# Will this change to a Trainium2 kernel pass its check?

The kernel runs 3 model parts in a row (tinystar, lstm, stablelm) on the 8 cores of one Trainium2 chip. It is written with Tile and Bass and kept as a source tree under src/, which a build step joins into one file. The check builds it, runs it in the instruction-level simulator with the race detector on, and compares the outputs with a reference. The source before the change passes.

## The change

~~~diff
--- a/src/duet.py
+++ b/src/duet.py
@@ -44,8 +44,8 @@
         return piece
     def stored(self, *tensors):
         return lambda s: s.hold(s.dve, s.stated + 1, *tensors)
-    def own_inputs(self, s):
-        project.own_columns(s, self.c, self.ls, s.dve)
+    def own_inputs(self, i):
+        return lambda s: project.own_columns(s, self.c, self.ls, s.dve, i)
     def own_rows(self, *steps):
         def piece(s):
             for i, n in enumerate(steps):
@@ -83,17 +83,17 @@
     def turned_mix(self, half):
         return lambda s: self.decode.turn(s, half)
     def ahead(self):
-        return {0: {FORGET: (self.warm(6),)}, 2: {FORGET: (self.own_rows(1),), IN: (self.first_rows(1),)}, 5: {FORGET: (self.weigh(1),)},
+        return {0: {FORGET: (self.warm(3),)}, 2: {FORGET: (self.own_rows(1),), IN: (self.first_rows(1),)}, 5: {FORGET: (self.weigh(1),)},
                 7: {FORGET: (self.taken(1),), CELL: (self.total(0), self.total(1)), OUT: (self.turned_mix(0), self.turned_mix(1))}}
     def turned(self, s):
         heads.turned(s, self.arena, self.c, self.sl)
     def pieces(self):
         low, high, y0, y1 = (0, 1), (2, 3), list(self.outputs.y0.values()), self.outputs.y1
         return (
-            (self.second_drive, self.pump(2), self.drive(1, low), self.turn(6)),
-            (self.drive(1, high), self.own_inputs, self.pump(2), self.drive(2, low), self.own_rows(0), self.first_rows(0), self.warm(3, 7), self.decode.prepare,
+            (self.second_drive, self.pump(2), self.warm(4), self.turn(9)),
+            (self.own_inputs(0), self.pump(2), self.drive(1, low + high), self.own_rows(0), self.first_rows(0), self.drive(2, low), self.decode.prepare,
              self.turn(3), self.stored(y0[0])),
-            (self.pump(3), self.drive(2, high), self.drive(3, low + high), self.warm(4, 7), self.turn(3)),
+            (self.pump(3), self.drive(2, high), self.drive(3, low + high), self.warm(4, 7), self.own_inputs(1), self.fold(1), self.own_inputs(2)),
             (self.pump(2), self.turned, self.fold(2), self.qkv(0), self.qkv(1), self.rotate, self.stored(y0[1])),
             (self.own_columns, self.pump(2), self.queries, self.scores(0), self.pump(1), self.rows(0), self.new_scores, self.scores(1), self.weigh(0),
              self.rows(1)),
@@ -110,7 +110,8 @@
         mixes = [lambda h=h: self.exchange.gather(sl.mixall[h][:].rearrange("p r u b -> p r (u b)"), sl.mixt[h][:].rearrange("p u b -> p (u b)"))
                  for h in range(2)]
         ahead = {2: [lambda: self.exchange.gather(sl.x[:], ls.first[:])], 7: mixes}
-        behind = (first(0), first(1) + store(0), [], first(2) + store(1), first(3, 0), first(4) + store(2, 3), first(5) + store(4),
+        inputs = lambda i: [lambda: start.send_inputs(ls, self.exchange, i)]
+        behind = (inputs(1) + first(0), inputs(2) + first(1) + store(0), [], first(2) + store(1), first(3, 0), first(4) + store(2, 3), first(5) + store(4),
                   self.rows_sent(1) + store(5) + [lambda i=i: out.store_rows(i, act=True) for i in range(2)])
         return [(ahead.get(n, []), b) for n, b in enumerate(behind)]
     def rows_sent(self, *pairs):
@@ -118,13 +119,12 @@
     def run(self, outputs):
         self.outputs = outputs
         lanes, arena, c, ls, sl, ahead = self.lanes, self.arena, self.c, self.ls, self.sl, self.ahead()
-        start.send_inputs(ls, self.exchange)
+        start.send_inputs(ls, self.exchange, 0)
         with Section(lanes, "start_state") as s:
             start.start_state(s, arena, c, ls)
             for n in (1, 2):
                 heads.shift(s, arena, c, sl, n, 1 + n)
             c.table(s, Act.Exp)
-            heads.fold(s, sl, 1)
         for n, (pieces, sends) in enumerate(zip(self.pieces(), self.sends())):
             steps.run(lanes, arena, c, ls, n, self.stream, self.exchange, pieces, sends, ahead.get(n, {}))
             if n == 2:
--- a/src/lstm/cell.py
+++ b/src/lstm/cell.py
@@ -1,5 +1,5 @@
 from src.common.types import P, Act, Alu
-from src.lstm.config import CELL, FORGET, FT, IN, KT, OUT, SEQS
+from src.lstm.config import CELL, FORGET, FT, IN, KT, OUT, SEQS, sent
 PAIR = (0, 1, 0, 2)
 ORDER = (FORGET, IN, CELL, OUT)
 def gate(arena, i, t, q):
@@ -21,7 +21,7 @@
                 last = nc.tensor.matmul(out, lhsT=p.w_in[:, k, q * P:(q + 1) * P], rhs=p.inputs(2 * i + t, k), start=i > 0 and q == IN and k == 0,
                                         stop=False, skip_group_check=True)
     s.pe.mark(last)
-    s.done(s.pe, p.w_in, *(p.xt[min(2 * i + t, 1)] for t in steps), arena.pairs[PAIR[i]])
+    s.done(s.pe, p.w_in, *(p.xt[sent(2 * i + t)[0]] for t in steps), arena.pairs[PAIR[i]])
 def back(s, arena, p, i, t, q, state):
     for k in range(KT):
         last = s.lanes.nc.tensor.matmul(gate(arena, i, t, q), lhsT=p.w_back[:, k, q * P:(q + 1) * P], rhs=state[:, k, :],
--- a/src/lstm/config.py
+++ b/src/lstm/config.py
@@ -3,5 +3,10 @@
 FT = 6
 FIRST_I, PER = 32, 12
 IN, FORGET, CELL, OUT = range(4)
-AHEAD = (1, STEPS - 1)
+AHEAD = (2, 4, 2)
+def sent(n):
+    i = 0
+    while n >= AHEAD[i]:
+        n, i = n - AHEAD[i], i + 1
+    return i, n
 
--- a/src/lstm/plan.py
+++ b/src/lstm/plan.py
@@ -1,10 +1,10 @@
 from src.common.types import BF16, F32, P
 from src.common.norm import STATS
-from src.lstm.config import AHEAD, FT, HID, KT, PER, SEQS, STEPS
+from src.lstm.config import AHEAD, FT, HID, KT, PER, SEQS, STEPS, sent
 class Plan:
     def inputs(self, n, k):
-        src = self.xt[0] if n == 0 else self.xt[1]
-        return src[:].rearrange("p r (n f b) -> p n f r b", f=FT, b=PER)[:, max(n - 1, 0), k]
+        i, at = sent(n)
+        return self.xt[i][:].rearrange("p r (n f b) -> p n f r b", f=FT, b=PER)[:, at, k]
     def __init__(self, arena):
         early = arena.region("act", skip=3072)
         self.xt = [early.take(f"ls_xt{i}", [P, 8, n * FT * PER], BF16) for i, n in enumerate(AHEAD)]
@@ -12,7 +12,11 @@
         self.state = [act.take(f"ls_state{i}", [P, KT, SEQS], BF16) for i in range(STEPS)]
         h0t = act.at
         self.h0t = act.take("ls_h0t", [P, KT, SEQS], BF16)
-        self.xown = arena.place("ls_xown", [P, STEPS, SEQS], BF16, h0t)
+        at = h0t
+        self.xown = []
+        for i, n in enumerate(AHEAD):
+            self.xown.append(arena.place(f"ls_xown{i}", [P, n, SEQS], BF16, at))
+            at += n * SEQS * 2
         act = arena.region("act", skip=36 * 1024)
         self.send = [act.take(f"ls_send{i}", [P, SEQS], BF16) for i in range(2)]
         self.cell = [act.take(f"ls_cell{i}", [P, SEQS], F32) for i in range(2)]
--- a/src/lstm/project.py
+++ b/src/lstm/project.py
@@ -2,27 +2,31 @@
 from src.common import moves
 from src.common.norm import beside, features
 from src.common.types import P
-from src.lstm.config import AHEAD, FT, KT, PER, SEQS
+from src.lstm.config import FT, KT, PER, SEQS, sent
 FIRST = (slice(0, SEQS), slice(SEQS, P))
-def own_columns(s, c, p, lane):
+def own_columns(s, c, p, lane, i):
     copy = s.lanes.nc.scalar.copy if lane is s.act else s.lanes.nc.vector.tensor_copy
-    for i, n in enumerate(AHEAD):
-        src = p.xt[i][:].rearrange("p r (n f b) -> p n f r b", f=FT, b=PER)[:, :, bass.ds(c.pid % FT, 1)]
-        out = p.xown[:, i:i + n, :].rearrange("p n (f r b) -> p n f r b", f=1, r=8)
-        lane.mark(copy(out, src))
-    lane.mark(copy(p.natural[:].rearrange("p (b r) -> p r b", r=8), c.ident[0:SEQS, 0:SEQS].rearrange("p (r b) -> p r b", r=8)))
-    s.give(p.xown.name, lane)
-    s.hand(lane, p.xown, p.natural)
-    s.done(lane, c.ident, *p.xt)
+    src = p.xt[i][:].rearrange("p r (n f b) -> p n f r b", f=FT, b=PER)[:, :, bass.ds(c.pid % FT, 1)]
+    out = p.xown[i][:].rearrange("p n (f r b) -> p n f r b", f=1, r=8)
+    lane.mark(copy(out, src))
+    s.give(p.xown[i].name, lane)
+    s.hand(lane, p.xown[i])
+    s.done(lane, p.xt[i])
+    if i == 0:
+        lane.mark(copy(p.natural[:].rearrange("p (b r) -> p r b", r=8), c.ident[0:SEQS, 0:SEQS].rearrange("p (r b) -> p r b", r=8)))
+        s.give(p.natural.name, lane)
+        s.hand(lane, p.natural)
+        s.done(lane, c.ident)
 def rows(s, arena, c, p, n, bank, lane):
     nc, (y1, t) = s.lanes.nc, p.rows(n)
     ps = arena.bank(bank)[0:SEQS, 0:P]
-    s.claim(s.pe, bank, p.xown.name)
+    i, at = sent(n)
+    s.claim(s.pe, bank, p.xown[i].name)
     for k in range(KT):
         nc.tensor.matmul(ps, lhsT=p.state[n][:, k, :], rhs=p.w_own[:, k, :], start=k == 0, stop=False)
-    nc.tensor.matmul(ps, lhsT=p.xown[:, n, :], rhs=c.ident[:], start=False, stop=False)
+    nc.tensor.matmul(ps, lhsT=p.xown[i][:, at, :], rhs=c.ident[:], start=False, stop=False)
     k = s.pe.mark(nc.tensor.matmul(ps, lhsT=c.ones[:, 0:SEQS], rhs=p.b_out[:], start=False, stop=True))
-    s.done(s.pe, p.w_own, p.state[n], p.xown, p.b_out, c.ident, c.ones, arena.pairs[bank // 2])
+    s.done(s.pe, p.w_own, p.state[n], p.xown[i], p.b_out, c.ident, c.ones, arena.pairs[bank // 2])
     k = moves.copy_after(s, lane, y1[:, t, :], ps, (s.pe, k))
     s.give(bank, lane, k)
     s.give(("rows", n), lane, k)
@@ -31,7 +35,7 @@
 def first_rows(s, arena, p, n, bank):
     nc, part = s.lanes.nc, FIRST[n]
     ps = arena.bank(bank)[part, 0:P]
-    s.claim(s.pe, bank, ("rows", n))
+    s.claim(s.pe, bank, ("rows", n), p.natural.name)
     n = s.pe.mark(nc.tensor.matmul(ps, lhsT=p.natural[:, 0:part.stop - part.start], rhs=p.y1[0][:, n, :], start=True, stop=True))
     out = p.first[part, :]
     s.give(bank, s.dve, moves.copy_after(s, s.dve, features(out), ps, (s.pe, n)))
--- a/src/lstm/start.py
+++ b/src/lstm/start.py
@@ -15,11 +15,9 @@
     for lane, _ in ready:
         s.done(lane, p.y0)
     s.done(s.pe, p.y0, c.ident, arena.pairs[3])
-def send_inputs(p, exchange):
-    first = 0
-    for xt, n in zip(p.xt, AHEAD):
-        exchange.gather(xt[:], p.xsend[:, first:first + n].rearrange("p n f b -> p (n f b)"))
-        first += n
+def send_inputs(p, exchange, i):
+    first, n = sum(AHEAD[:i]), AHEAD[i]
+    exchange.gather(p.xt[i][:], p.xsend[:, first:first + n].rearrange("p n f b -> p (n f b)"))
 def start_state(s, arena, c, p):
     nc = s.lanes.nc
     ps = arena.bank16(4)
--- a/src/schedule.py
+++ b/src/schedule.py
@@ -6,7 +6,7 @@
 from src.duet import Duet, Early
 from src.outputs import Outputs
 from src.lstm import load as lstm_load
-from src.lstm.config import STEPS
+from src.lstm.config import AHEAD, STEPS
 from src.lstm.plan import Plan as LstmPlan
 from src.stablelm import load as stablelm_load
 from src.stablelm.keys import Keys
@@ -14,7 +14,7 @@
 from src.tinystar import layers as tinystar
 from src.tinystar import load as tinystar_load
 from src.tinystar.plan import Plan as TinystarPlan
-SENDS = 2 + 2 * 2 + 2 + STEPS + 6 + 1 + STEPS // 2 + 1 + 2 + 2 + 1
+SENDS = 2 + 2 * 2 + len(AHEAD) + STEPS + 6 + 1 + STEPS // 2 + 1 + 2 + 2 + 1
 DMAS = RING + 5
 def all_loads(ins, c, ts, ls, sl):
     first, second = tinystar_load.loads(ins, ts, 0), tinystar_load.loads(ins, ts, 1)
~~~

## Review

The diff splits ls_xt and ls_xown in three, moves the gathers of shares 1 and 2 into the steps of src/duet.py, and moves fold(1) out of start_state. What do the unchanged parts of src/duet.py call for each piece, in what order, and which steps read the second and third share of inputs?

~~~text
$ cat -n src/duet.py | sed -n '1,80p'
1	from src.common import norm
2	from src.common.order import Section
3	from src.common.types import Act
4	from src.common.warm import warm
5	from src.lstm import cell, project, start, steps
6	from src.lstm.config import CELL, FORGET, IN, OUT
7	from src.stablelm import attend, heads, load, output
8	class Early:
9	    def __init__(self, lanes, arena, c, ls, sl, keys, ins, vectors):
10	        self.arena, self.c, self.ls, self.sl, self.keys, self.ins, self.lane = arena, c, ls, sl, keys, ins, vectors
11	    def vectors(self, s):
12	        load.small(s, self.ins, self.sl, self.lane)
13	    def columns(self, s):
14	        load.columns(s, self.arena, self.c, self.sl, 4)
15	    def hidden(self, s):
16	        self.keys.turn(s, 20)
17	    def wait(self, s):
18	        heads.shift(s, self.arena, self.c, self.sl, 0, 4)
19	        heads.fold(s, self.sl, 0)
20	    def hand_over(self, s, ready):
21	        start.turned(s, self.arena, self.c, self.ls, ready)
22	class Duet:
23	    def __init__(self, lanes, arena, c, ls, sl, keys, stream, exchange):
24	        self.lanes, self.arena, self.c, self.ls, self.sl, self.stream, self.exchange = lanes, arena, c, ls, sl, stream, exchange
25	        self.keys, self.decode, self.own = keys, attend.Decode(lanes.nc, arena, c, sl), lanes.dma()
26	    def turn(self, n):
27	        return lambda s: self.keys.turn(s, n)
28	    def pump(self, n, behind=False):
29	        def piece(s):
30	            if behind:
31	                s.sp.wait(s.dve, s.dve.n)
32	            self.stream.pump(s, n, 2)
33	        return piece
34	    def drive(self, i, quarters, step=(0, 1)):
35	        return lambda s: cell.drive(s, self.arena, self.ls, i, quarters, step)
36	    def second_drive(self, s):
37	        self.drive(0, range(4), (1,))(s)
38	    def fold(self, n):
39	        return lambda s: heads.fold(s, self.sl, n)
40	    def warm(self, n, bank=5):
41	        def piece(s):
42	            warm(s, self.arena, bank, self.c.ident[:], self.ls.w_back[:, 0, :], n)
43	            s.done(s.pe, self.c.ident)
44	        return piece
45	    def stored(self, *tensors):
46	        return lambda s: s.hold(s.dve, s.stated + 1, *tensors)
47	    def own_inputs(self, s):
48	        project.own_columns(s, self.c, self.ls, s.dve)
49	    def own_rows(self, *steps):
50	        def piece(s):
51	            for i, n in enumerate(steps):
52	                project.rows(s, self.arena, self.c, self.ls, n, 7 - i % 2, s.dve if i % 2 else s.act)
53	        return piece
54	    def first_rows(self, n):
55	        return lambda s: project.first_rows(s, self.arena, self.ls, n, 6)
56	    def own_columns(self, s):
57	        load.own_input(s, self.c, self.sl, self.own)
58	    def qkv(self, part):
59	        return lambda s: heads.project(s, self.arena, self.c, self.sl, part)
60	    def rotate(self, s):
61	        heads.rotate(s, self.sl)
62	    def queries(self, s):
63	        heads.spread(s, self.arena, self.c, self.sl, self.decode)
64	    def new_scores(self, s):
65	        heads.new_scores(s, self.arena, self.sl)
66	    def scores(self, g):
67	        return lambda s: self.decode.scores(s, g)
68	    def rows(self, *groups):
69	        return lambda s: self.decode.rows(s, *groups)
70	    def weigh(self, g):
71	        return lambda s: self.decode.weigh(s, g)
72	    def spread(self, g):
73	        return lambda s: self.decode.spread(s, g)
74	    def mixed(self, g):
75	        return lambda s: self.decode.mix(s, g)
76	    def taken(self, half):
77	        def piece(s):
78	            self.decode.take(s, 2 * half)
79	            self.decode.take(s, 2 * half + 1)
80	        return piece
~~~

Lines 36-53 show second_drive projecting i=0, t=1, and own_rows(*steps) alternating banks 7 and 6 with act first. Which order do pieces(), sends() and run() give the gathers, projections and own_inputs, and what runs after steps.run?

~~~text
$ cat -n src/duet.py | sed -n '80,150p'
80	        return piece
81	    def total(self, half):
82	        return lambda s: self.decode.total(s, half)
83	    def turned_mix(self, half):
84	        return lambda s: self.decode.turn(s, half)
85	    def ahead(self):
86	        return {0: {FORGET: (self.warm(6),)}, 2: {FORGET: (self.own_rows(1),), IN: (self.first_rows(1),)}, 5: {FORGET: (self.weigh(1),)},
87	                7: {FORGET: (self.taken(1),), CELL: (self.total(0), self.total(1)), OUT: (self.turned_mix(0), self.turned_mix(1))}}
88	    def turned(self, s):
89	        heads.turned(s, self.arena, self.c, self.sl)
90	    def pieces(self):
91	        low, high, y0, y1 = (0, 1), (2, 3), list(self.outputs.y0.values()), self.outputs.y1
92	        return (
93	            (self.second_drive, self.pump(2), self.drive(1, low), self.turn(6)),
94	            (self.drive(1, high), self.own_inputs, self.pump(2), self.drive(2, low), self.own_rows(0), self.first_rows(0), self.warm(3, 7), self.decode.prepare,
95	             self.turn(3), self.stored(y0[0])),
96	            (self.pump(3), self.drive(2, high), self.drive(3, low + high), self.warm(4, 7), self.turn(3)),
97	            (self.pump(2), self.turned, self.fold(2), self.qkv(0), self.qkv(1), self.rotate, self.stored(y0[1])),
98	            (self.own_columns, self.pump(2), self.queries, self.scores(0), self.pump(1), self.rows(0), self.new_scores, self.scores(1), self.weigh(0),
99	             self.rows(1)),
100	            (self.pump(2), self.scores(2), self.scores(3), self.rows(2), self.spread(0), self.rows(3), self.weigh(2), self.qkv(2), self.mixed(0), self.weigh(3),
101	             self.spread(1), self.stored(*y0[2:4])),
102	            (self.pump(3), self.mixed(1), self.spread(2), self.own_rows(3), self.spread(3), self.mixed(2), self.taken(0), self.decode.new_share, self.mixed(3),
103	             self.stored(y0[4])),
104	            (self.own_rows(2, 4, 5, 6), self.stored(y0[5], y1[0])),
105	        )
106	    def sends(self):
107	        ls, sl, out = self.ls, self.sl, self.outputs
108	        first = lambda n, *rows: [lambda: self.exchange.to_first(*(out.rows(ls, i) for i in rows), kept=[out.tokens(ls, n)])]
109	        store = lambda *ns: [lambda: out.store_tokens(*ns)]
110	        mixes = [lambda h=h: self.exchange.gather(sl.mixall[h][:].rearrange("p r u b -> p r (u b)"), sl.mixt[h][:].rearrange("p u b -> p (u b)"))
111	                 for h in range(2)]
112	        ahead = {2: [lambda: self.exchange.gather(sl.x[:], ls.first[:])], 7: mixes}
113	        behind = (first(0), first(1) + store(0), [], first(2) + store(1), first(3, 0), first(4) + store(2, 3), first(5) + store(4),
114	                  self.rows_sent(1) + store(5) + [lambda i=i: out.store_rows(i, act=True) for i in range(2)])
115	        return [(ahead.get(n, []), b) for n, b in enumerate(behind)]
116	    def rows_sent(self, *pairs):
117	        return [lambda: self.exchange.to_first(*(self.outputs.rows(self.ls, i) for i in pairs))]
118	    def run(self, outputs):
119	        self.outputs = outputs
120	        lanes, arena, c, ls, sl, ahead = self.lanes, self.arena, self.c, self.ls, self.sl, self.ahead()
121	        start.send_inputs(ls, self.exchange)
122	        with Section(lanes, "start_state") as s:
123	            start.start_state(s, arena, c, ls)
124	            for n in (1, 2):
125	                heads.shift(s, arena, c, sl, n, 1 + n)
126	            c.table(s, Act.Exp)
127	            heads.fold(s, sl, 1)
128	        for n, (pieces, sends) in enumerate(zip(self.pieces(), self.sends())):
129	            steps.run(lanes, arena, c, ls, n, self.stream, self.exchange, pieces, sends, ahead.get(n, {}))
130	            if n == 2:
131	                with Section(lanes, "statistics") as s:
132	                    heads.statistics(s, sl)
133	                norm.power(lanes, c, sl, self.exchange.cc.last_trigger)
134	                with Section(lanes, "centre") as s:
135	                    heads.centre(s, sl)
136	        for half in range(2):
137	            output.run(lanes, arena, sl, half)
138	        with Section(lanes, "rows") as s:
139	            self.own_rows(7)(s)
140	        rows = [outputs.rows(ls, *at) for at in ((2,), (3, 0), (3, 1))]
141	        last = [(sl.y2all[half][part], sl.y2[half][part], lambda r, half=half, part=part: sl.y2all[half][part, r, :], range(8))
142	                for half, part in enumerate((slice(0, 64), slice(64, 128)))]
143	        self.exchange.to_first(*rows[:2], *last, rows[2], settle=ls.y0[:])
144	        for at in ((2,), (3, 0), (3, 1)):
145	            outputs.store_rows(*at)
146	        for half in range(2):
147	            outputs.store_last(sl.y2all[half], half)
~~~

The diff passes the gathers of shares 1 and 2 as sends of steps.run, a call that src/duet.py imports from src/lstm. Where in a step are the pieces, the ahead hooks and the sends placed, and with what waits?

~~~text
$ cat -n src/lstm/steps.py | sed -n '1,70p'
1	from src.common.order import Section
2	from src.lstm import cell
3	def run(lanes, arena, c, p, n, stream, exchange, pieces, sends, ahead):
4	    i, t = divmod(n, 2)
5	    with Section(lanes, f"step{n}") as s:
6	        s.early(s.pe, arena.pairs[cell.PAIR[i]])
7	        s.early(s.act, p.gate, p.prod, arena.pairs[cell.PAIR[i]])
8	        s.early(s.dve, p.gate, p.prod, *p.cell, p.send[t])
9	        state = p.state[n - 1] if n else p.h0t
10	        if n == 0:
11	            for q in cell.ORDER:
12	                cell.back(s, arena, p, 0, 0, q, state)
13	        def add(q):
14	            for piece in ahead.get(q, ()):
15	                piece(s)
16	            if n == 0:
17	                cell.drive(s, arena, p, 0, (q,), (0,))
18	                return s.pe.n
19	            return s.pe.mark(cell.back(s, arena, p, i, t, q, state))
20	        cell.advance(s, arena, p, i, t, add)
21	        s.give(p.w_back.name, s.pe)
22	        s.done(s.pe, p.w_back, state, arena.pairs[cell.PAIR[i]])
23	        s.stated = s.dve.n - 1
24	        stream.behind(s, s.dve, s.stated)
25	        for piece in pieces:
26	            piece(s)
27	    for send in sends[0]:
28	        send()
29	    exchange.gather(p.state[n][:], p.send[t][:])
30	    for send in sends[1]:
31	        send()
~~~

Step n puts sends[1] after the gather of state n (src/lstm/steps.py 27-31), so shares 1 and 2 are sent after steps 0 and 1 and first read in steps 1 and 2. What do give, hand and done, which the new own_columns uses, record, and what do claim and hold wait for?

~~~text
$ cat -n src/common/order.py | sed -n '1,80p'
1	class Lane:
2	    def __init__(self, engine, sem):
3	        self.engine, self.sem, self.n, self.seen = engine, sem, 0, {}
4	    def mark(self, inst, by=1):
5	        inst.then_inc(self.sem, by)
6	        self.n += by
7	        return self.n
8	    def wait(self, other, n):
9	        if n > self.seen.get(other, 0):
10	            self.engine.wait_ge(other.sem, n)
11	            self.seen[other] = n
12	    def wait_self(self):
13	        self.wait(self, self.n)
14	class Lanes:
15	    def __init__(self, tc, dmas):
16	        nc = tc.nc
17	        self.tc, self.nc = tc, nc
18	        self.spare = [tc.alloc_semaphore(f"dma{i}") for i in range(dmas)]
19	        self.pe = Lane(nc.tensor, tc.alloc_semaphore("lane_pe"))
20	        self.act = Lane(nc.scalar, tc.alloc_semaphore("lane_act"))
21	        self.dve = Lane(nc.vector, tc.alloc_semaphore("lane_dve"))
22	        self.pool = Lane(nc.gpsimd, tc.alloc_semaphore("lane_pool"))
23	        self.sp = Lane(nc.sync, None)
24	        self.dmas = []
25	    def dma(self):
26	        lane = Lane(None, self.spare.pop(0))
27	        self.dmas.append(lane)
28	        return lane
29	class Section:
30	    def __init__(self, lanes, name):
31	        self.lanes, self.name, self.keys, self.credits, self.arrivals = lanes, name, {}, {}, {}
32	        self.ends, self.hands, self.banks, self.started = {}, [], {}, []
33	        self.pe, self.act, self.dve, self.pool, self.sp = lanes.pe, lanes.act, lanes.dve, lanes.pool, lanes.sp
34	    def _all(self):
35	        return [self.pe, self.act, self.dve, self.pool, self.sp, *self.lanes.dmas]
36	    def __enter__(self):
37	        for lane in self._all():
38	            lane.n, lane.seen = 0, {}
39	        self.guard = self.lanes.tc.tile_critical(name=self.name, done=self.keys)
40	        self.guard.__enter__()
41	        return self
42	    def done(self, lane, *tensors):
43	        self.banks.update({(lane, t.name): (lane.n, t) for t in tensors if t.name.startswith("banks")})
44	        self.ends.setdefault(lane, {}).update((t.name, t) for t in tensors if not t.name.startswith("banks"))
45	    def hand(self, lane, *tensors, skip=0):
46	        self.hands.append((lane, lane.n + skip, tensors))
47	    def alone(self, c, lane, *tensors):
48	        self.hand(lane, *tensors)
49	        lane.mark(lane.engine.copy(c.spark[:], c.minus_half[:]) if lane is self.act else lane.engine.engine_nop())
50	    def hold(self, lane, n, *tensors):
51	        self.hands.append((lane, n, tensors))
52	        self.early(self.sp, *tensors)
53	    def early(self, lane, *tensors):
54	        lane.engine.clobber_nop([lane.engine.lower_ap(t[:]) for t in tensors])
55	    def give(self, what, lane, n=None):
56	        self.credits.setdefault(what, []).append((lane, lane.n if n is None else n))
57	    def claim(self, lane, *what):
58	        for one in what:
59	            for other, n in self.credits.pop(one, ()):
60	                lane.wait(other, n)
61	    def arrived(self, lane, tensor):
62	        for dma, n in self.arrivals.get(tensor.name, ()):
63	            lane.wait(dma, n)
64	    def load(self, lane, out, in_, *tensors, engine=None, run=None):
65	        cap = {"max_dma_last_dim": run} if run else {}
66	        n = lane.mark((engine or self.lanes.nc.sync).dma_start(out=out, in_=in_, **cap), 16)
67	        if tensors:
68	            self.done(lane, *tensors)
69	        return n
70	    def __exit__(self, *args):
71	        if args[0] is None:
72	            for (lane, _), (n, bank) in self.banks.items():
73	                self.keys.setdefault((lane.sem, n), []).append(bank[:])
74	            for lane, n, tensors in self.hands:
75	                self.keys.setdefault((lane.sem, min(n, lane.n)), []).extend(t[:] for t in tensors)
76	            for lane in self._all():
77	                if lane.n:
78	                    self.keys.setdefault((lane.sem, lane.n), []).extend(t[:] for t in self.ends.get(lane, {}).values())
79	        return self.guard.__exit__(*args)
~~~

The first of the four modules imported at src/duet.py line 5, cell, decides matmul start flags and bank pairs of the moved drive(1). Which waits stand around drive, back and advance, and what do they announce?

~~~text
$ cat -n src/lstm/cell.py | sed -n '1,80p'
1	from src.common.types import P, Act, Alu
2	from src.lstm.config import CELL, FORGET, FT, IN, KT, OUT, SEQS
3	PAIR = (0, 1, 0, 2)
4	ORDER = (FORGET, IN, CELL, OUT)
5	def gate(arena, i, t, q):
6	    bank = t if q in (FORGET, CELL) else 1 - t
7	    return arena.bank(2 * PAIR[i] + bank)[:, q * SEQS:(q + 1) * SEQS]
8	def inner(q):
9	    return 1.0 if q == CELL else 0.5
10	def fold(s, p):
11	    both = p.w_in[:, 0:2, :]
12	    s.dve.mark(s.lanes.nc.vector.tensor_tensor(both, both, p.w_in[:, FT:KT, :], Alu.add))
13	    s.hand(s.dve, p.w_in)
14	def drive(s, arena, p, i, quarters, steps=(0, 1)):
15	    nc = s.lanes.nc
16	    s.claim(s.pe, ("gates", PAIR[i]))
17	    for q in quarters:
18	        for t in steps:
19	            out = gate(arena, i, t, q)
20	            for k in range(FT):
21	                last = nc.tensor.matmul(out, lhsT=p.w_in[:, k, q * P:(q + 1) * P], rhs=p.inputs(2 * i + t, k), start=i > 0 and q == IN and k == 0,
22	                                        stop=False, skip_group_check=True)
23	    s.pe.mark(last)
24	    s.done(s.pe, p.w_in, *(p.xt[min(2 * i + t, 1)] for t in steps), arena.pairs[PAIR[i]])
25	def back(s, arena, p, i, t, q, state):
26	    for k in range(KT):
27	        last = s.lanes.nc.tensor.matmul(gate(arena, i, t, q), lhsT=p.w_back[:, k, q * P:(q + 1) * P], rhs=state[:, k, :],
28	                                        start=i + t == 0 and q in (FORGET, IN) and k == 0, stop=k == KT - 1, skip_group_check=True)
29	    return last
30	def advance(s, arena, p, i, t, add):
31	    nc = s.lanes.nc
32	    old, new = p.cell[t], p.cell[1 - t]
33	    over = {CELL: FORGET, OUT: IN}
34	    read = {}
35	    for q in ORDER:
36	        if q in over:
37	            s.pe.wait(s.act, read[over[q]])
38	        s.act.wait(s.pe, add(q))
39	        read[q] = s.act.mark(nc.scalar.activation(p.gate[:, q, :], gate(arena, i, t, q), Act.Tanh, bias=p.b_gate[:, q:q + 1], scale=inner(q)))
40	        if q == IN:
41	            s.dve.wait(s.act, read[FORGET])
42	            s.dve.mark(nc.vector.scalar_tensor_tensor(p.prod[:, 1, :], p.gate[:, FORGET, :], 1.0, old[:], Alu.add, Alu.mult))
43	        if q == CELL:
44	            s.dve.wait(s.act, read[q])
45	            s.dve.mark(nc.vector.scalar_tensor_tensor(p.prod[:, 0, :], p.gate[:, IN, :], 1.0, p.gate[:, q, :], Alu.add, Alu.mult))
46	            s.dve.wait_self()
47	            summed = s.dve.mark(nc.vector.tensor_tensor(p.prod[:, 1, :], p.prod[:, 0, :], p.prod[:, 1, :], Alu.add))
48	    s.give(("gates", PAIR[i]), s.act)
49	    s.done(s.act, arena.pairs[PAIR[i]])
50	    s.act.wait(s.dve, summed)
51	    n = s.act.mark(nc.scalar.activation(p.prod[:, 0, :], p.prod[:, 1, :], Act.Tanh, scale=0.5))
52	    s.dve.wait(s.act, read[OUT])
53	    s.dve.mark(nc.vector.tensor_scalar(p.gate[:, OUT, :], p.gate[:, OUT, :], 0.5, 0.5, Alu.mult, Alu.add))
54	    s.dve.wait_self()
55	    s.dve.mark(nc.vector.tensor_scalar(new[:], p.prod[:, 1, :], 0.5, None, Alu.mult))
56	    s.dve.wait(s.act, n)
57	    s.hand(s.act, p.gate, p.prod)
58	    s.done(s.act, p.b_gate)
59	    s.dve.mark(nc.vector.tensor_tensor(p.send[t][:], p.gate[:, OUT, :], p.prod[:, 0, :], Alu.mult))
60	    s.hand(s.dve, p.send[t])
61	    s.dve.mark(nc.vector.engine_nop())
62	    s.hand(s.dve, p.gate, p.prod, *p.cell)
~~~

The diff changes p.xown, the placement at ls_h0t, natural and xt. Which lines over the whole of src/ name these tiles, the send count and the gathers, so that each remaining reader or neighbour in memory is known?

~~~text
$ grep -rnE 'xown|\.natural|\.xt\b|xsend|h0t|AHEAD|SENDS|DMAS|"act"|own_columns|send_inputs|heads\.fold' src
src/duet.py:19:        heads.fold(s, self.sl, 0)
src/duet.py:39:        return lambda s: heads.fold(s, self.sl, n)
src/duet.py:48:        project.own_columns(s, self.c, self.ls, s.dve)
src/duet.py:56:    def own_columns(self, s):
src/duet.py:98:            (self.own_columns, self.pump(2), self.queries, self.scores(0), self.pump(1), self.rows(0), self.new_scores, self.scores(1), self.weigh(0),
src/duet.py:121:        start.send_inputs(ls, self.exchange)
src/duet.py:127:            heads.fold(s, sl, 1)
src/tinystar/start.py:31:    gap = arena.region("act", skip=36 * 1024).take("gap", [P, 2 * P], F32)
src/tinystar/plan.py:6:        act = arena.region("act")
src/tinystar/plan.py:11:        act = arena.region("act", skip=12 * 1024)
src/tinystar/plan.py:35:        self.tokens = arena.region("act", skip=37 * 1024).take("ts_tokens", [P, D], BF16)
src/tinystar/plan.py:38:        late = arena.region("act", skip=43904)
src/schedule.py:17:SENDS = 2 + 2 * 2 + 2 + STEPS + 6 + 1 + STEPS // 2 + 1 + 2 + 2 + 1
src/schedule.py:18:DMAS = RING + 5
src/schedule.py:38:    arena, lanes = Arena(nc), Lanes(tc, DMAS)
src/schedule.py:47:    buffers = [*(t[:] for t in (*ts.kvall, *ts.htx, ts.partx, *ls.xt, *ls.state, sl.x, *sl.mixall, *sl.y2all)), *outputs.buffers()]
src/schedule.py:48:    with Exchange(tc, SENDS, buffers) as exchange:
src/common/arena.py:6:    "act": (17 * KB, 47616),
src/lstm/config.py:6:AHEAD = (1, STEPS - 1)
src/lstm/start.py:4:from src.lstm.config import AHEAD, FIRST_I, KT, PER, SEQS
src/lstm/start.py:6:    out = p.xsend[:].rearrange("p s f b -> p f s b")
src/lstm/start.py:13:        s.hand(lane, p.xsend)
src/lstm/start.py:18:def send_inputs(p, exchange):
src/lstm/start.py:20:    for xt, n in zip(p.xt, AHEAD):
src/lstm/start.py:21:        exchange.gather(xt[:], p.xsend[:, first:first + n].rearrange("p n f b -> p (n f b)"))
src/lstm/start.py:29:    moves.copy_after(s, s.dve, by_core(p.h0t[:]), natural(ps[:, 0:KT * SEQS]), (s.pe, n))
src/lstm/start.py:30:    s.hand(s.dve, p.h0t)
src/lstm/project.py:5:from src.lstm.config import AHEAD, FT, KT, PER, SEQS
src/lstm/project.py:7:def own_columns(s, c, p, lane):
src/lstm/project.py:9:    for i, n in enumerate(AHEAD):
src/lstm/project.py:10:        src = p.xt[i][:].rearrange("p r (n f b) -> p n f r b", f=FT, b=PER)[:, :, bass.ds(c.pid % FT, 1)]
src/lstm/project.py:11:        out = p.xown[:, i:i + n, :].rearrange("p n (f r b) -> p n f r b", f=1, r=8)
src/lstm/project.py:13:    lane.mark(copy(p.natural[:].rearrange("p (b r) -> p r b", r=8), c.ident[0:SEQS, 0:SEQS].rearrange("p (r b) -> p r b", r=8)))
src/lstm/project.py:14:    s.give(p.xown.name, lane)
src/lstm/project.py:15:    s.hand(lane, p.xown, p.natural)
src/lstm/project.py:16:    s.done(lane, c.ident, *p.xt)
src/lstm/project.py:20:    s.claim(s.pe, bank, p.xown.name)
src/lstm/project.py:23:    nc.tensor.matmul(ps, lhsT=p.xown[:, n, :], rhs=c.ident[:], start=False, stop=False)
src/lstm/project.py:25:    s.done(s.pe, p.w_own, p.state[n], p.xown, p.b_out, c.ident, c.ones, arena.pairs[bank // 2])
src/lstm/project.py:35:    n = s.pe.mark(nc.tensor.matmul(ps, lhsT=p.natural[:, 0:part.stop - part.start], rhs=p.y1[0][:, n, :], start=True, stop=True))
(67 lines in all)
~~~

The grep cut off at 40 of 67 lines, so it shows natural read in src/lstm/project.py 35 but not the placements; order.py shows that claim waits only on credits of its Section. Which lines of src/lstm and src/stablelm place the tiles around xt, xown and natural, and who does the unfinished list name?

~~~text
$ grep -rnE 'region\(|\.take\(|place\(|act\.at|early\.|= at|natural' src/lstm
src/lstm/start.py:28:    natural = lambda t: t.rearrange("p (k b r) -> p k r b", r=8, b=PER)
src/lstm/start.py:29:    moves.copy_after(s, s.dve, by_core(p.h0t[:]), natural(ps[:, 0:KT * SEQS]), (s.pe, n))
src/lstm/start.py:34:    moves.copy_after(s, s.act, by_core(p.cell[0][:].unsqueeze(1)), natural(ps[:, 0:SEQS]), (s.pe, n))
src/lstm/project.py:13:    lane.mark(copy(p.natural[:].rearrange("p (b r) -> p r b", r=8), c.ident[0:SEQS, 0:SEQS].rearrange("p (r b) -> p r b", r=8)))
src/lstm/project.py:15:    s.hand(lane, p.xown, p.natural)
src/lstm/project.py:35:    n = s.pe.mark(nc.tensor.matmul(ps, lhsT=p.natural[:, 0:part.stop - part.start], rhs=p.y1[0][:, n, :], start=True, stop=True))
src/lstm/project.py:41:    s.done(s.pe, p.natural, arena.pairs[bank // 2])
src/lstm/plan.py:9:        early = arena.region("act", skip=3072)
src/lstm/plan.py:10:        self.xt = [early.take(f"ls_xt{i}", [P, 8, n * FT * PER], BF16) for i, n in enumerate(AHEAD)]
src/lstm/plan.py:11:        act = arena.region("act", skip=12 * 1024)
src/lstm/plan.py:12:        self.state = [act.take(f"ls_state{i}", [P, KT, SEQS], BF16) for i in range(STEPS)]
src/lstm/plan.py:13:        h0t = act.at
src/lstm/plan.py:14:        self.h0t = act.take("ls_h0t", [P, KT, SEQS], BF16)
src/lstm/plan.py:15:        self.xown = arena.place("ls_xown", [P, STEPS, SEQS], BF16, h0t)
src/lstm/plan.py:16:        act = arena.region("act", skip=36 * 1024)
src/lstm/plan.py:17:        self.send = [act.take(f"ls_send{i}", [P, SEQS], BF16) for i in range(2)]
src/lstm/plan.py:18:        self.cell = [act.take(f"ls_cell{i}", [P, SEQS], F32) for i in range(2)]
src/lstm/plan.py:19:        self.gate = act.take("ls_gate", [P, 4, SEQS], F32)
src/lstm/plan.py:20:        self.prod = act.take("ls_prod", [P, 2, SEQS], F32)
src/lstm/plan.py:21:        self.xsend = act.take("ls_xsend", [P, STEPS, FT, PER], BF16)
src/lstm/plan.py:22:        self.y1 = [act.take(f"ls_y1{i}", [SEQS, 2, P], BF16) for i in range(3)] + [act.take(f"ls_y13{i}", [SEQS, 1, P], BF16) for i in range(2)]
src/lstm/plan.py:23:        self.y0 = arena.region("act", skip=46080).take("y0", [P, FT * P], BF16)
src/lstm/plan.py:24:        const = arena.region("const", skip=11 * 1024)
src/lstm/plan.py:25:        self.w_own = const.take("ls_w_own", [P, KT, P], BF16)
src/lstm/plan.py:26:        self.b_out = const.take("ls_b_out", [P, P], BF16)
src/lstm/plan.py:27:        self.b_in = const.take("ls_b_in", [4, P], BF16)
src/lstm/plan.py:28:        self.b_gate = const.take("ls_b_gate", [P, 4], F32)
src/lstm/plan.py:29:        self.natural = const.take("ls_natural", [SEQS, SEQS], BF16)
src/lstm/plan.py:30:        raw = arena.region("raw")
src/lstm/plan.py:31:        self.w_in = raw.take("ls_w_in", [P, KT, 4 * P], BF16)
src/lstm/plan.py:32:        self.w_back = raw.take("ls_w_back", [P, KT, 4 * P], BF16)
src/lstm/plan.py:33:        keys = arena.region("keys", skip=60 * 1024 + P)
src/lstm/plan.py:34:        self.h0 = [keys.take(f"ls_h0{i}", [SEQS, HID // 2], BF16) for i in range(2)]
src/lstm/plan.py:35:        late = arena.region("ring", skip=62 * 1024)
src/lstm/plan.py:36:        self.c0 = late.take("ls_c0", [SEQS, P], BF16)
src/lstm/plan.py:37:        self.first = late.take("ls_first", [P, P // 2 + STATS], F32)
~~~

src/lstm/plan.py 9-23 puts xt at 3072 of region act, state at 12 KiB, h0t and xown after it, xsend in the run from 36 KiB; natural is in const. Does src/stablelm place tiles over these bytes that may be live before the later gathers?

~~~text
$ cat -n src/stablelm/plan.py | sed -n '1,80p'
1	from src.common.types import BF16, F32, P
2	from src.common.norm import STATS
3	from src.stablelm.config import BATCH, CHUNK, GROUPS, HALF, HEADS, KT, OWN, PER, ROT, RUN
4	KB = 1024
5	VALUES = (("ring", 9 * KB), ("ring", 18 * KB), ("ring", 27 * KB), ("ring", 36 * KB), ("raw", 0), ("ring", 0), ("keys", 0), ("keys", 8 * KB))
6	class Plan:
7	    def __init__(self, arena):
8	        const = arena.region("const", skip=14 * KB + 512)
9	        self.rows = const.take("sl_rows", [2 * KT, P], BF16)
10	        self.gain = const.take("sl_gain", [P, KT], F32)
11	        self.shift = const.take("sl_shift", [P, KT], BF16)
12	        self.shifted = const.take("sl_shifted", [P, 6], F32)
13	        self.bias = const.take("sl_bias", [P, 3 * OWN], BF16)
14	        self.cs16 = const.take("sl_cs16", [P, 4, ROT], BF16)
15	        self.cs = const.take("sl_cs", [P, 4, ROT], F32)
16	        self.stack = const.take("sl_stack", [P, OWN // HEADS], BF16)
17	        self.place = const.take("sl_place", [P, PER], F32)
18	        self.quarter = const.take("sl_quarter", [P, GROUPS], F32)
19	        self.w = [arena.region("ring", skip=skip * KB).take(f"sl_w{n}", [P, KT, OWN], BF16) for n, skip in (("q", 0), ("k", 45), ("v", 54))]
20	        self.w_o = arena.region("ring", skip=45 * KB).take("sl_w_o", [P, KT, OWN], BF16)
21	        keys = arena.region("keys")
22	        self.keys = [keys.take(f"sl_k{i}", [P, CHUNK, P, 2], BF16) for i in range(BATCH // CHUNK)]
23	        keys = arena.region("keys", skip=P)
24	        self.raw = [keys.take(f"sl_raw{i}", [P, CHUNK, RUN], BF16) for i in range(BATCH // CHUNK)]
25	        places = [(name, skip + at) for name, skip in VALUES for at in (0, 4 * KB)]
26	        self.values = [arena.region(name, skip=skip).take(f"sl_v{i}", [P, CHUNK, RUN], BF16) for i, (name, skip) in enumerate(places)]
27	        early = arena.region("act")
28	        self.x = early.take("sl_x", [P, 8, P // 2 + STATS], F32)
29	        self.xown = early.take("sl_xown", [P, OWN], BF16)
30	        self.mv = early.take("sl_mv", [P, 2], F32)
31	        self.rstd = early.take("sl_rstd", [P, 1], F32)
32	        self.stat = early.take("sl_stat", [P, 8, GROUPS], F32)
33	        early = arena.region("act", skip=26112)
34	        self.ht = early.take("sl_ht", [P, KT // 2, P], BF16)
35	        self.m1 = early.take("sl_m1", [P, HEADS, P], BF16)
36	        self.mix32 = early.take("sl_mix32", [P, OWN], F32)
37	        early = arena.region("act", skip=26112 + 4 * KB)
38	        self.qkv = early.take("sl_qkv", [P, 3 * OWN], F32)
39	        self.rot = early.take("sl_rot", [P, 2, 8 * 2 * ROT], F32)
40	        self.qd = early.take("sl_qd", [P, OWN], BF16)
41	        self.qx = early.take("sl_qx", [P, 2, HEADS, BATCH], BF16)
42	        assert early.at <= arena.region("act", skip=36 * KB).at
43	        late = arena.region("act", skip=7 * KB)
44	        self.y2all = [late.take(f"sl_y2all{i}", [P, 8, OWN], BF16) for i in range(2)]
45	        self.xn = arena.region("act", skip=43904).take("sl_xn", [P, HALF], BF16)
46	        dead = arena.region("const", skip=2 * KB)
47	        self.scores = dead.take("sl_scores", [P, GROUPS, P], F32)
48	        self.back = dead.take("sl_back", [P, GROUPS, P], BF16)
49	        self.weights = dead.take("sl_weights", [P, GROUPS, P], BF16)
50	        self.px = [dead.take(f"sl_px{g}", [P, 2, 8, PER], BF16) for g in range(GROUPS)]
51	        self.conv = dead.take("sl_conv", [P, 2, P], F32)
52	        assert dead.at <= arena.region("const", skip=11 * KB).at
53	        late = arena.region("act", skip=34 * KB)
54	        self.mixb = late.take("sl_mixb", [P, OWN], BF16)
55	        self.mixt = [late.take(f"sl_mixt{i}", [P, 2, P // 2], BF16) for i in range(2)]
56	        self.y2 = [late.take(f"sl_y2{i}", [P, OWN], BF16) for i in range(2)]
57	        late = arena.region("act", skip=3 * KB)
58	        self.mixall = [late.take(f"sl_mixall{i}", [P, 8, 2, P // 2], BF16) for i in range(2)]
~~~

No tile of stablelm takes bytes between 3 KiB and 12 KiB by step 2 on these lines except later ones (y2all, mixall). The diff also turns keys earlier: 9, then 3, then none. Does Keys.turn in src/stablelm/keys.py find each chunk loaded, and which banks does it use?

~~~text
$ cat -n src/stablelm/keys.py | sed -n '1,80p'
1	from src.common.types import F32
2	from src.stablelm.config import CHUNK
3	BLOCK = 4
4	class Keys:
5	    def __init__(self, p):
6	        self.p, self.next = p, 0
7	    def turn(self, s, n):
8	        for q in range(self.next, self.next + n):
9	            i, at = q * BLOCK // CHUNK, q * BLOCK % CHUNK
10	            raw, keys = self.p.raw[i], self.p.keys[i]
11	            s.arrived(s.dve, raw)
12	            s.dve.wait_self()
13	            src = raw[:, at:at + BLOCK, :].rearrange("p b n -> p (b n)").bitcast(F32)
14	            out = keys[:, at:at + BLOCK].rearrange("p b n t -> p (b n t)").bitcast(F32)
15	            s.give(("turned", keys.name), s.dve, s.dve.mark(s.lanes.nc.vector.transpose(out, src)))
16	            s.done(s.dve, raw, keys)
17	        self.next += n
~~~

Each turn of src/stablelm/keys.py is a DVE transpose after arrived(raw), which waits only for loads recorded in this Section. By turn 31 in step 1 the last raw chunk is read, near ls_h0 at 60 KiB of keys. Which lines issue the load of that chunk, and before which Section?

~~~text
$ grep -rnE '\.raw\b|raw\[|Stream\(|def (pump|behind|warm|fold|shift|statistics|centre|gather)|\.pump\(|values\[|^(CHUNK|BATCH|RUN|GROUPS|KT|RING|OWN)|^[A-Z, ]+ = [0-9]|\.behind\(|claim\(.*bank|all_loads' src
src/duet.py:28:    def pump(self, n, behind=False):
src/duet.py:32:            self.stream.pump(s, n, 2)
src/duet.py:38:    def fold(self, n):
src/duet.py:40:    def warm(self, n, bank=5):
src/duet.py:93:            (self.second_drive, self.pump(2), self.drive(1, low), self.turn(6)),
src/duet.py:94:            (self.drive(1, high), self.own_inputs, self.pump(2), self.drive(2, low), self.own_rows(0), self.first_rows(0), self.warm(3, 7), self.decode.prepare,
src/duet.py:96:            (self.pump(3), self.drive(2, high), self.drive(3, low + high), self.warm(4, 7), self.turn(3)),
src/duet.py:97:            (self.pump(2), self.turned, self.fold(2), self.qkv(0), self.qkv(1), self.rotate, self.stored(y0[1])),
src/duet.py:98:            (self.own_columns, self.pump(2), self.queries, self.scores(0), self.pump(1), self.rows(0), self.new_scores, self.scores(1), self.weigh(0),
src/duet.py:100:            (self.pump(2), self.scores(2), self.scores(3), self.rows(2), self.spread(0), self.rows(3), self.weigh(2), self.qkv(2), self.mixed(0), self.weigh(3),
src/duet.py:102:            (self.pump(3), self.mixed(1), self.spread(2), self.own_rows(3), self.spread(3), self.mixed(2), self.taken(0), self.decode.new_share, self.mixed(3),
src/tinystar/config.py:1:LAYERS = 2
src/tinystar/config.py:2:TOKENS, D, HEADS, E, FFN = 1024, 768, 12, 64, 3072
src/tinystar/config.py:3:KT = D // 128
src/tinystar/config.py:6:EPS = 1e-5
src/tinystar/config.py:7:SCALE = 0.125
src/tinystar/config.py:9:JT = 8
src/tinystar/config.py:11:GROUPS, PER = 3, 4
src/tinystar/config.py:12:ROWS = 32
src/tinystar/config.py:14:VECTORS = 49
src/tinystar/start.py:35:        stream.pump(s, 1)
src/tinystar/start.py:37:        stream.pump(s, 1)
src/tinystar/project.py:47:        s.claim(s.pe, bank)
src/tinystar/project.py:71:        stream.behind(s, s.dve, s.dve.n)
src/tinystar/project.py:72:        stream.pump(s, loads[0])
src/tinystar/project.py:81:        stream.pump(s, loads[1])
src/tinystar/ffn.py:41:def statistics(s, arena, c, p, rhs):
src/tinystar/ffn.py:81:        stream.pump(s, loads[0])
src/tinystar/ffn.py:107:        stream.pump(s, loads[1])
src/tinystar/ffn.py:109:            stream.behind(s, s.dve, s.dve.n)
src/tinystar/ffn.py:110:            stream.pump(s, loads[2])
src/tinystar/attend.py:16:    def claim(self, *banks):
src/tinystar/attend.py:38:        self.claim(bank, *([bank + 1] if m > 1 else []))
src/tinystar/attend.py:71:        self.claim(bank)
src/tinystar/attend.py:92:            self.claim(bank)
src/tinystar/attend.py:136:        stream.pump(s, loads)
src/tinystar/attend.py:162:                    a.claim(bank)
src/schedule.py:17:SENDS = 2 + 2 * 2 + 2 + STEPS + 6 + 1 + STEPS // 2 + 1 + 2 + 2 + 1
src/schedule.py:19:def all_loads(ins, c, ts, ls, sl):
src/schedule.py:21:    keys = stablelm_load.cache(sl.raw, ins["stablelm_k_past"])
(96 lines in all)
~~~

The list shows the key loads built at src/schedule.py 21 and handed out by stream.pump. In all_loads, how far behind the start of the list does the last key chunk stand, and what follows it in the loads that steps 0, 1 and 2 pump?

~~~text
$ cat -n src/schedule.py | sed -n '17,95p'
17	SENDS = 2 + 2 * 2 + 2 + STEPS + 6 + 1 + STEPS // 2 + 1 + 2 + 2 + 1
18	DMAS = RING + 5
19	def all_loads(ins, c, ts, ls, sl):
20	    first, second = tinystar_load.loads(ins, ts, 0), tinystar_load.loads(ins, ts, 1)
21	    keys = stablelm_load.cache(sl.raw, ins["stablelm_k_past"])
22	    values = stablelm_load.cache(sl.values, ins["stablelm_v_past"])
23	    w_q, w_k, w_v, w_o = stablelm_load.weights(ins, sl)
24	    slots = ts.slots.tensors
25	    for i, load in enumerate(values[12:]):
26	        load.over(sl.keys[i])
27	    for i, slot in ((0, 1), (2, 2), (4, 3), (6, 4)):
28	        for load in values[i:i + 2]:
29	            load.over(slots[slot])
30	    w_back, w_in, h0a, h0b, c0, b_in, b_out, w_own = lstm_load.loads(ins, c, ls)
31	    for slot, loads in ((0, w_q), (5, w_k), (6, (c0, *w_v))):
32	        for load in loads:
33	            load.over(slots[slot])
34	    return [*first, *second[:3], w_back, w_in, h0a, h0b, b_in, b_out, w_own, *second[3:], c0, *w_k, *keys[:12], *w_q, *keys[12:15], *w_v,
35	            *values[:2], keys[15], *values[2:], *w_o]
36	def run(tc, ins, outs):
37	    nc = tc.nc
38	    arena, lanes = Arena(nc), Lanes(tc, DMAS)
39	    ts, ls, sl = TinystarPlan(arena), LstmPlan(arena), StablelmPlan(arena)
40	    stream = Stream(lanes)
41	    def first(s, c):
42	        tinystar_load.first(s, ins, c, ts, lanes.dma())
43	    c = Consts(lanes, arena, first, (*ts.rows, ls.b_out, sl.bias))
44	    outputs = Outputs(nc, outs, c.pid)
45	    stream.add(all_loads(ins, c, ts, ls, sl))
46	    keys, vectors = Keys(sl), [lanes.dma() for _ in range(2)]
47	    buffers = [*(t[:] for t in (*ts.kvall, *ts.htx, ts.partx, *ls.xt, *ls.state, sl.x, *sl.mixall, *sl.y2all)), *outputs.buffers()]
48	    with Exchange(tc, SENDS, buffers) as exchange:
49	        tinystar.run(lanes, arena, c, ts, stream, exchange, ins, vectors, ls.y0, Early(lanes, arena, c, ls, sl, keys, ins, vectors[1]))
50	        Duet(lanes, arena, c, ls, sl, keys, stream, exchange).run(outputs)
~~~

src/schedule.py 34-35 puts the last key chunk before values[2:] and w_o; steps 1 to 6 pump 15 loads, so it is likely out by step 0. Open are the gathers and moved fold: which tiles, engines and semaphores do Exchange, fold and shift name, and how do first_rows, Stream.pump and warm order theirs?

~~~text
$ grep -rnE 'class Exchange|def (gather|to_first|fold|shift|pump|behind|warm|weights|trigger|__enter__|__exit__|next)\b|sends|buffers|cc\.|last_trigger|\.w\[|p\.gain|load_slots|RING =|return \[|over\(' src
src/duet.py:20:    def hand_over(self, s, ready):
src/duet.py:28:    def pump(self, n, behind=False):
src/duet.py:38:    def fold(self, n):
src/duet.py:40:    def warm(self, n, bank=5):
src/duet.py:106:    def sends(self):
src/duet.py:115:        return [(ahead.get(n, []), b) for n, b in enumerate(behind)]
src/duet.py:117:        return [lambda: self.exchange.to_first(*(self.outputs.rows(self.ls, i) for i in pairs))]
src/duet.py:128:        for n, (pieces, sends) in enumerate(zip(self.pieces(), self.sends())):
src/duet.py:129:            steps.run(lanes, arena, c, ls, n, self.stream, self.exchange, pieces, sends, ahead.get(n, {}))
src/duet.py:133:                norm.power(lanes, c, sl, self.exchange.cc.last_trigger)
src/outputs.py:10:    def buffers(self):
src/outputs.py:11:        return [t[:, :, :] for t in (*self.y0.values(), *self.y1)]
src/tinystar/load.py:53:    return [key_value_weights(ins, p, l), *blocks(ins, p, l)]
src/schedule.py:26:        load.over(sl.keys[i])
src/schedule.py:29:            load.over(slots[slot])
src/schedule.py:33:            load.over(slots[slot])
src/schedule.py:34:    return [*first, *second[:3], w_back, w_in, h0a, h0b, b_in, b_out, w_own, *second[3:], c0, *w_k, *keys[:12], *w_q, *keys[12:15], *w_v,
src/schedule.py:47:    buffers = [*(t[:] for t in (*ts.kvall, *ts.htx, ts.partx, *ls.xt, *ls.state, sl.x, *sl.mixall, *sl.y2all)), *outputs.buffers()]
src/schedule.py:48:    with Exchange(tc, SENDS, buffers) as exchange:
src/common/warm.py:1:def warm(s, arena, bank, lhs, rhs, n):
src/common/stream.py:1:RING = 10
src/common/stream.py:5:    return [(out[:, i:i + n], in_[:, i:i + n]) for i in range(0, out.shape[1], n)]
src/common/stream.py:9:    def over(self, *tensors):
src/common/stream.py:37:    def behind(self, s, lane, n):
src/common/stream.py:40:    def pump(self, s, n=1, depth=RING):
src/common/order.py:35:        return [self.pe, self.act, self.dve, self.pool, self.sp, *self.lanes.dmas]
src/common/order.py:36:    def __enter__(self):
src/common/order.py:70:    def __exit__(self, *args):
src/common/exchange.py:5:class Exchange:
src/common/exchange.py:6:    def __init__(self, tc, sems, buffers):
src/common/exchange.py:8:        self.open = tc.collective(replica_groups=GROUPS, shared_outs=buffers, sems=sems)
src/common/exchange.py:9:    def __enter__(self):
src/common/exchange.py:11:        self.own = self.cc.sems[-1]
src/common/exchange.py:13:    def __exit__(self, *args):
src/common/exchange.py:15:            assert self.used + 1 == len(self.cc.sems), f"{self.used} sends"
src/common/exchange.py:17:    def gather(self, every, mine, pattern="R p f -> S p R f", hold=False):
src/common/exchange.py:18:        sem = self.cc.sems[self.used]
src/common/exchange.py:20:        inc = self.cc.remote_dma_broadcast_einops(every, mine, remote_sem=sem, repeat=pattern)
src/common/exchange.py:21:        self.cc.wait_inc(sem, inc, acquire=[every], block_collective=hold)
src/common/exchange.py:23:        sem = self.cc.sems[self.used]
(71 lines in all)
~~~

The last list showed that gather uses one semaphore of Exchange (exchange.py 17-21) and that __exit__ asserts the count; it did not show the bodies of heads.fold, heads.shift, warm or Stream.pump, so those stay open. Does the check confirm that the split gathers, the natural claim and the earlier key turns are ordered?

## Verdict

1. The change splits xt and xown into shares of 2, 4 and 2 steps, sends shares 1 and 2 after steps 0 and 1, and moves drive(1), key turns and fold(1).
2. Share use: sent(n) maps steps 2-5 to share 1, first read by drive(1) in step 1, and 6-7 to share 2, first read by drive(3) in step 2. steps.py 27-31 places both gathers earlier.
3. Memory: the shares cover the bytes that the old tiles covered. The plans read show no other tile placed on xsend, which now lives longer. xown still lies on h0t, read in step 0.
4. natural was covered by the xown credit, given after the two xown copies and the natural copy. Now xown[0] is given first, and first_rows claims natural's own credit. This is the weightiest risk, and it closes.
5. Banks: cell.py 16 and 48 make drive(2) claim pair 0. drive(1) writes IN first with start, on pair 1, before step 2 reads it.
6. Key turns: 20+9+3 equals the old 20+6+3+3. schedule.py 34-35 leaves 14 values and w_o behind keys[15]; steps 1 to 6 pump 15 loads, so step 0 likely issues it before turn 31 in step 1.
7. SENDS gains one, matching the third gather (exchange.py 15).
8. Open: the bodies of fold, shift, warm and pump. fold(1) stands before qkv in step 3, as fold(2) does, so a failure is unlikely.

Forecast: passes.

## The check

~~~text
tile_stack_tinystar_lstm_stablelm.py: 35 modules, 1836 lines
Relative error of output 0 in the simulator: 4.566e-03
Relative error of output 1 in the simulator: 4.889e-03
Relative error of output 2 in the simulator: 6.002e-03
1 passed
~~~

## What the pass rests on

The check passed, but a pass does not show why; the bodies of fold, shift, warm and pump stayed unread. The natural claim is the one new wait by which the earlier xown credit stays safe. Without it, does anything else order the DVE copy of ls_natural before the PE matmul in first_rows?

The claim of p.natural.name in first_rows makes PE wait for the DVE copy that writes ls_natural. The changed own_columns gives the credit of xown[0] before that copy, so the wait in rows(0) no longer covers that copy. The credit of rows(0) comes from ACT, whose copy waits for PE and not for the DVE copy. Without the claim, nothing that was read orders the write of ls_natural before the matmul of step 1, and the race detector should report the pair.

~~~diff
--- a/src/lstm/project.py
+++ b/src/lstm/project.py
@@ -35,7 +35,7 @@
 def first_rows(s, arena, p, n, bank):
     nc, part = s.lanes.nc, FIRST[n]
     ps = arena.bank(bank)[part, 0:P]
-    s.claim(s.pe, bank, ("rows", n), p.natural.name)
+    s.claim(s.pe, bank, ("rows", n))
     n = s.pe.mark(nc.tensor.matmul(ps, lhsT=p.natural[:, 0:part.stop - part.start], rhs=p.y1[0][:, n, :], start=True, stop=True))
     out = p.first[part, :]
     s.give(bank, s.dve, moves.copy_after(s, s.dve, features(out), ps, (s.pe, n)))
~~~

Data race: the race detector raises RaceCondition between the DVE write of ls_natural in own_columns and the PE read of it in first_rows, in step 1. The build itself should accept the patch.

~~~text
tile_stack_tinystar_lstm_stablelm.py: 35 modules, 1836 lines
E   concourse.bass_interp.WorkerRaceCondition: Worker process crashed during simulation: 1 (exit code 1), 2 (exit code 1), 3 (exit code 1), 4 (exit code 1), 5 (exit code 1), 6 (exit code 1), 7 (exit code 1), 8 (exit code 1)
E   Worker 1 raised bass_rust.RaceCondition: Single-core race (core 0)
E   READ(timed_kernel/ls_natural_176) without proper synchronization with prior op WRITE(timed_kernel/ls_natural_176) which is DVE instruction #206, but this READ is only synchronized with DVE instructions through #205.
E   Prior Instruction I-3239 : DVE TensorCopy out=[dt.bfloat16@timed_kernel/ls_natural_176_set:[[96, 96], [1, 8], [8, 12]]] in=[dt.bfloat16@timed_kernel/ident_275_set:[[128, 96], [1, 96]]]  update:S[lane_dve]++1 layer=timed_kernel
E   Current Instruction I-3304 :  PE Matmult wait:S[lane_act]>=174 out=[dt.float32@banks67_set:[[1024, 96], [1, 128]]] in=[dt.bfloat16@timed_kernel/ls_y10_166_set:[[256, 96], [1, 128]], dt.bfloat16@timed_kernel/ls_natural_176_set:[[96, 96], [1, 96]]] start_tensor_calc=True stop_tensor_calc=True tile_size=(128, 128) tile_position=(0, 0)  update:S[lane_pe]++1 layer=timed_kernel
E   Prior WRITE AP: PhysicalAccessPattern(ap=[[96, 96], [1, 8], [8, 12]], offset=0, dtype=dt.bfloat16, dynamic_ap_info=None, memref='timed_kernel/ls_natural_176', memsetref='timed_kernel/ls_natural_176_set', shape_register=None, bass_ap=None)
E   Current READ AP: PhysicalAccessPattern(ap=[[96, 96], [1, 96]], offset=0, dtype=dt.bfloat16, dynamic_ap_info=None, memref='timed_kernel/ls_natural_176', memsetref='timed_kernel/ls_natural_176_set', shape_register=None, bass_ap=None)
E   Shadow view of prior WRITE:1235
E   Shadow view of current READ:1279
E   Prior Instruction Traceback:
E     File "test_sim_stack_tinystar_lstm_stablelm.py", line 1161, in test_tile_stack_tinystar_lstm_stablelm
E       _rtest()
E     File "test_sim_stack_tinystar_lstm_stablelm.py", line 867, in test_tile_stack_tinystar_lstm_stablelm
E       _ret = tile_stack_tinystar_lstm_stablelm_kernel(tc, ins, outs)
E     File "src/main.py:10, in tile_stack_tinystar_lstm_stablelm_kernel
E       schedule__run(tc, ins, outs)
E     File "src/schedule.py:50, in schedule__run
E       duet__Duet(lanes, arena, c, ls, sl, keys, stream, exchange).run(outputs)
E     File "src/duet.py:129, in run
E       lstm_steps__run(lanes, arena, c, ls, n, self.stream, self.exchange, pieces, sends, ahead.get(n, {}))
E     File "src/lstm/steps.py:26, in lstm_steps__run
E       piece(s)
E     File "src/duet.py:48, in <lambda>
E       return lambda s: lstm_project__own_columns(s, self.c, self.ls, s.dve, i)
E     File "src/lstm/project.py:16, in lstm_project__own_columns
E       lane.mark(copy(p.natural[:].rearrange("p (b r) -> p r b", r=8), c.ident[0:lstm_config__SEQS, 0:lstm_config__SEQS].rearrange("p (r b) -> p r b", r=8)))
E   Current Instruction Traceback:
E     File "test_sim_stack_tinystar_lstm_stablelm.py", line 1161, in test_tile_stack_tinystar_lstm_stablelm
E       _rtest()
E     File "test_sim_stack_tinystar_lstm_stablelm.py", line 867, in test_tile_stack_tinystar_lstm_stablelm
E       _ret = tile_stack_tinystar_lstm_stablelm_kernel(tc, ins, outs)
E     File "src/main.py:10, in tile_stack_tinystar_lstm_stablelm_kernel
E       schedule__run(tc, ins, outs)
E     File "src/schedule.py:50, in schedule__run
E       duet__Duet(lanes, arena, c, ls, sl, keys, stream, exchange).run(outputs)
E     File "src/duet.py:129, in run
E       lstm_steps__run(lanes, arena, c, ls, n, self.stream, self.exchange, pieces, sends, ahead.get(n, {}))
E     File "src/lstm/steps.py:26, in lstm_steps__run
E       piece(s)
E     File "src/duet.py:55, in <lambda>
...
E     File "src/lstm/project.py:39, in lstm_project__first_rows
E       n = s.pe.mark(nc.tensor.matmul(ps, lhsT=p.natural[:, 0:part.stop - part.start], rhs=p.y1[0][:, n, :], start=True, stop=True))
E   caused by RuntimeError: in instruction I-3304: OpDebugInfo(OpDebugInfoData { op_name: None, tensorizer_id: None, filename: Some("tile_stack_tinystar_lstm_stablelm.py"), lineno: Some(441), bass_funcname: Some("lstm_project__first_rows"), kernel_name: Some("test_tile_stack_tinystar_lstm_stablelm:timed_kernel"), 
E   (The other workers' errors are in this exception's `raised`, and on stderr.)
1 failed
~~~

## Why

In src/lstm/project.py the changed own_columns gives the credit of xown[0] before DVE copies ls_natural, so the wait in rows stops one DVE instruction short of that copy. The new claim of p.natural.name in first_rows makes PE wait for it. With that claim alone removed, the run ended in RaceCondition: the PE read of ls_natural was synchronized with DVE instructions through #205, while the write was #206. The changed kernel with the claim passed. The runs do not isolate the split gathers, the overlap of xown with ls_h0t, the earlier key turns or the moved drive(1) and fold(1). In these runs, the read of ls_natural in step 1 held where PE had waited for a DVE count that included its copy, and failed where the count stopped one instruction earlier.

Read before the verdict: src/duet.py:1-80, src/duet.py:80-150, src/lstm/steps.py:1-70, src/common/order.py:1-80, src/lstm/cell.py:1-80, src/stablelm/plan.py:1-80, src/stablelm/keys.py:1-80, src/schedule.py:17-95.
